# Will this change to a Trainium2 kernel pass its check?

The kernel runs 3 model parts in a row (ast, owsm, falcon3) on the 8 cores of one Trainium2 chip. It is written with Tile and Bass and kept as a source tree under src/, which a build step joins into one file. The check builds it, runs it in the instruction-level simulator with the race detector on, and compares the outputs with a reference. The source before the change passes.

## The change

~~~diff
--- a/src/ast/first.py
+++ b/src/ast/first.py
@@ -50,9 +50,9 @@
         for k in range(KT):
             mm = self.nc.tensor.transpose(self.place(g, k)[1][:, 128 * j:128 * j + 128], s.a["xhats"][:, GROUPS[g][j], 128 * k:128 * k + 128], s.a["ident"][:])
         self.turned[g] = s.pe.step(mm)
-    def gains(self, g):
+    def gains(self, g, tiles=range(KT)):
         s, nc, t = self.s, self.nc, 128 * GROUPS[g][0]
-        for k in range(KT):
+        for k in tiles:
             (b, ps), gain, bias = self.place(g, k), s.cols[0].col("a0g_a", k), s.cols[0].col("a0b_a", k)
             line, out = s.dve if k // 3 >= ON_DVE[g] else s.act, s.a["hallk"][:, k, t:t + 128 * len(GROUPS[g])]
             line.wait(self.turned[g], s.cols[0].ready)
@@ -76,31 +76,33 @@
         return pe.step(mm)
 def run(s, landed, meanwhile):
     f = First(s, landed)
-    x = s.a["xall"][:, 0]
-    s.pe.wait(landed[0])
-    warm.keep(s, 0, 6, x)
+    s.pe.wait(s.zeroed)
+    warm.keep(s, 0, 8, s.a["rows"])
     f.stats(0)
     f.stats(1)
-    s.cols[0].turn(s.ident, 1)
+    biases, row = project.biases(s, 0)
     f.centre(0)
     f.turn(0, 0)
-    warm.keep(s, 0, 3, x)
+    warm.keep(s, 0, 2, s.a["rows"])
+    s.cols[0].turn(s.ident, 1)
     f.stats(2)
     f.centre(1)
     f.turn(0, 1)
-    warm.keep(s, 0, 2, x)
-    f.gains(0)
-    biases, row = project.biases(s, 0)
+    warm.keep(s, 0, 2, s.a["rows"])
+    f.gains(0, range(2))
     f.stats(3)
     f.centre(2)
     f.turn(1, 0)
-    f.keys_and_queries(0)
+    f.gains(0, range(2, 4))
+    f.keys_and_queries(0, range(2))
     f.stats(4)
     f.centre(3)
     f.turn(1, 1)
-    f.gains(1)
+    f.gains(0, range(4, KT))
+    f.keys_and_queries(0, range(2, KT))
     f.centre(4)
     f.turn(2, 0)
+    f.gains(1)
     f.keys_and_queries(1)
     f.gains(2)
     meanwhile()
--- a/src/ast/project.py
+++ b/src/ast/project.py
@@ -8,8 +8,8 @@
 COLUMNS = {QA: ("q", 0), QB: ("q", 128), KA: ("k", 0), KB: ("k", 128)}
 PART = {"q": 0, "k": 192, "v": 384}
 def biases(s, l):
-    _, columns = fold.bias_columns(s, 1, 0, [(f"a{l}b_{n}", lo, [], []) for n, lo in COLUMNS.values()], [s.qrows.ready()])
-    return columns, fold.value_row(s, 1, f"a{l}b_v", 192, [], [])[1]
+    _, columns = fold.bias_columns(s, 1, 0, [(f"a{l}b_{n}", lo, [], []) for n, lo in COLUMNS.values()], [s.qrows.ready()], s.act)
+    return columns, fold.value_row(s, 1, f"a{l}b_v", 192, [], [], s.act)[1]
 def prepare(s, l):
     w = s.stream.get(f"a{l}qkv", s.pe, s.dve)
     norm_bias = [s.cols[0].col16(f"a{l}b_a", k) for k in range(KT)]
--- a/src/common/fold.py
+++ b/src/common/fold.py
@@ -1,6 +1,10 @@
 from concourse import mybir
 ALU = mybir.AluOpType
-def bias_columns(s, bank, at, columns, after):
+def _copy(s, line, out, ps, used):
+    line = line or s.dve
+    line.wait(used)
+    return line.step((s.nc.scalar.copy if line is s.act else s.nc.vector.tensor_copy)(out, ps))
+def bias_columns(s, bank, at, columns, after, line=None):
     nc, pe, n = s.nc, s.pe, len(columns)
     pe.wait(*after)
     s.free.take(pe, of=[bank])
@@ -10,11 +14,10 @@
         for k, w in enumerate(tiles):
             mm = nc.tensor.matmul(ps[:, i:i + 1], w, norm_bias[k], start=False, stop=k == len(tiles) - 1)
     used = pe.step(mm)
-    s.dve.wait(used)
-    done = s.dve.step(nc.vector.tensor_copy(s.a["biases"][:, at:at + n], ps))
+    done = _copy(s, line, s.a["biases"][:, at:at + n], ps, used)
     s.free.give(bank, done)
     return used, done
-def value_row(s, bank, name, n, tiles, norm_bias):
+def value_row(s, bank, name, n, tiles, norm_bias, line=None):
     nc, pe = s.nc, s.pe
     s.free.take(pe, of=[bank])
     ps = s.a.bank(bank, n)
@@ -22,8 +25,7 @@
     for k, w in enumerate(tiles):
         mm = nc.tensor.matmul(ps, norm_bias[k].broadcast_to([128, 128]), w, start=False, stop=k == len(tiles) - 1)
     used = pe.step(mm)
-    s.dve.wait(used)
-    done = s.dve.step(nc.vector.tensor_copy(s.a["vrow"][0:1, 0:n], ps[0:1]))
+    done = _copy(s, line, s.a["vrow"][0:1, 0:n], ps[0:1], used)
     s.free.give(bank, done)
     return used, done
 def gains(s, out, w, columns, after):
--- a/src/common/setup.py
+++ b/src/common/setup.py
@@ -15,29 +15,31 @@
     for c, eps in ((norm.EPS, 1e-5), (norm.EPS6, 1e-6)):
         s.act.wait(s.dve.step(nc.vector.memset(a["stats"][:, c:c + 1], eps)))
     ones = s.dve.step(nc.vector.memset(a["raw"][:, 0, :], 1.0))
-    zeroed = consts.fill(s, s.dve, "qrows")
+    zeroed, s.zeroed = consts.fill(s, s.dve, "qrows"), consts.fill(s, s.dve, "rows")
     s.ident = consts.identity(s, ones)
-    for part in (a["qt"][0:64, 0, 320:640], a["qt"][64:128, 0, 0:320], a["qt"][64:128, 1, 0:320], a["kt"][64:128, 1, :], a["vrow"][:]):
-        s.dve.step(nc.vector.memset(part, 0.0))
+    for part in (a["vrow"][:], a["qt"][:, 0, :], a["qt"][:, 1, 0:320], a["kt"][:, 1, :]):
+        s.filled = s.pool.step(nc.gpsimd.memset(part, 0.0))
+    s.act.wait(s.filled)
     s.core(s.pe)
     s.pe.wait(s.ident)
     s.cols = [Columns(s, s.act, 0, ast_plan.columns(ins), ast_plan.BIAS16)]
     s.qrows = Rows(s, "qrows", s.sp, ast_plan.projection_rows(ins), zeroed)
-    s.stream.allow("a0oB")
+    s.stream.allow("a0qkv")
     s.own = Loads(s.tc, "own")
     s.own.start(nc.sync.dma_start(out=a["y_bf"][0:T, 0:768], in_=ins["ast_x"][bass.ds(s.core(s.sp) * T, T), :]))
     s.stream.allow("a0up3")
     return landed
 def rest(s):
     nc, a, ins = s.nc, s.a, s.ins
-    zeroed = consts.fill(s, s.dve, "rows")
+    s.dve.wait(s.filled)
+    s.pool.wait(s.dve.last())
     consts.fill(s, s.pool, "send")
     s.flip = consts.flip(s)
     s.core(s.pool)
     s.pool.wait(s.own.all())
     s.own = s.pool.step(nc.gpsimd.tensor_copy(a["x"][0:T, 0:768], a["y_bf"][0:T, 0:768]))
     s.free.give("y_bf", s.own)
-    s.rows = Rows(s, "rows", s.sp, ast_plan.rows(ins) + owsm_plan.rows(ins), zeroed)
+    s.rows = Rows(s, "rows", s.sp, ast_plan.rows(ins) + owsm_plan.rows(ins), s.pe.last())
     s.qrows.more(s.sp, owsm_plan.projection_rows(ins))
     s.stream.allow(ast_config.LOADS[0][0])
     s.cols += [Columns(s, s.sp, 1, owsm_plan.columns(ins) + owsm_plan.taps(ins), owsm_plan.BIAS16, 16), Columns(s, s.sp, 2, owsm_plan.merge_taps(ins) + falcon_plan.columns(ins))]
~~~

## Review

The diff moves fills of qt, kt and vrow to the pool engine, keeps warm on rows, splits gains and keys_and_queries by tile, and copies layer 0's biases on act. The first file to read is src/ast/first.py, the hunk with run: which tiles, banks and waits do gains and keys_and_queries use, and does keys_and_queries accept a second argument?

~~~text
$ cat -n src/ast/first.py | sed -n '1,80p'
1	import concourse.bass as bass
2	from concourse import mybir
3	from src.ast import project
4	from src.ast.config import BIAS_BANK, D, HALF, KT, Q
5	from src.common import norm, warm
6	from src.common.arena import C, P
7	from src.common.order import Loads
8	ALU, ACT = mybir.AluOpType, mybir.ActivationFunctionType
9	GROUPS = ((0, 1), (2, 3), (4,))
10	CORES = ((0, 3), (3, 6), (6, 8))
11	BANKS = ((6, 7), (1, 5), (6, 7))
12	ON_DVE = (2, 1, 1)
13	BLOCKS = ((192, 0, 0, 2), (320, 128, 4, 3))
14	ROOT = 10
15	def load(s):
16	    x, marks = s.ins["ast_x"][:, :].rearrange("(i p) f -> p i f", p=P), []
17	    for lo, hi in ((0, 1), (1, 3), (3, 5)):
18	        loads = Loads(s.tc, f"x{lo}")
19	        loads.start(s.nc.sync.dma_start(out=s.a["xall"][:, lo:hi], in_=x[:, lo:hi]))
20	        marks += [loads.all()] * (hi - lo)
21	    return marks
22	class First:
23	    def __init__(self, s, landed):
24	        self.s, self.nc, self.landed = s, s.nc, landed
25	        self.root, self.centred, self.turned, self.ready = {}, {}, {}, {}
26	        self.half = bass.ds((s.core(s.pe) % 2) * HALF, HALF)
27	    def col(self, at, n=1):
28	        return self.s.a["stats"][:, at:at + n]
29	    def stats(self, i):
30	        s, nc, v, act = self.s, self.nc, self.s.dve, self.s.act
31	        v.wait(self.landed[i])
32	        for h in range(2):
33	            mark = v.step(nc.vector.bn_stats(s.a["small"][:, 12 * i + 6 * h:12 * i + 6 * h + 6], s.a["xall"][:, i, 384 * h:384 * h + 384]))
34	        v.wait(mark)
35	        act.wait(v.step(nc.vector.bn_aggr(self.col(2 * i, 2), s.a["small"][:, 12 * i:12 * i + 12])))
36	        act.wait(act.step(nc.scalar.activation(self.col(ROOT + i), self.col(2 * i + 1), ACT.Ln, bias=self.col(norm.EPS))))
37	        self.root[i] = act.step(nc.scalar.activation(self.col(ROOT + i), self.col(ROOT + i), ACT.Exp, scale=-0.5))
38	    def centre(self, i):
39	        s, v = self.s, self.s.dve
40	        v.wait(self.root[i])
41	        self.centred[i] = v.step(self.nc.vector.tensor_scalar(s.a["xhats"][:, i], s.a["xall"][:, i], self.col(2 * i), self.col(ROOT + i), ALU.subtract, ALU.mult))
42	    def place(self, g, k):
43	        n = 128 * len(GROUPS[g])
44	        return BANKS[g][k // 3], self.s.a.bank_bf(BANKS[g][k // 3], 1024)[:, n * (k % 3):n * (k % 3) + n]
45	    def turn(self, g, j):
46	        s = self.s
47	        s.pe.wait(self.centred[GROUPS[g][j]])
48	        if j == 0:
49	            s.free.take(s.pe, of=BANKS[g])
50	        for k in range(KT):
51	            mm = self.nc.tensor.transpose(self.place(g, k)[1][:, 128 * j:128 * j + 128], s.a["xhats"][:, GROUPS[g][j], 128 * k:128 * k + 128], s.a["ident"][:])
52	        self.turned[g] = s.pe.step(mm)
53	    def gains(self, g):
54	        s, nc, t = self.s, self.nc, 128 * GROUPS[g][0]
55	        for k in range(KT):
56	            (b, ps), gain, bias = self.place(g, k), s.cols[0].col("a0g_a", k), s.cols[0].col("a0b_a", k)
57	            line, out = s.dve if k // 3 >= ON_DVE[g] else s.act, s.a["hallk"][:, k, t:t + 128 * len(GROUPS[g])]
58	            line.wait(self.turned[g], s.cols[0].ready)
59	            if line is s.dve:
60	                self.ready[g, k] = line.step(nc.vector.tensor_scalar(out, ps, gain, bias, ALU.mult, ALU.add))
61	            else:
62	                self.ready[g, k] = line.step(nc.scalar.activation(out, ps, ACT.Identity, bias=bias, scale=gain))
63	            s.free.give(b, self.ready[g, k])
64	    def keys_and_queries(self, g, tiles=range(KT), blocks=BLOCKS):
65	        s, a, pe, w = self.s, self.s.a, self.s.pe, self.s.stream.get("a0qkv")
66	        t, n, (c0, c1) = 128 * GROUPS[g][0], 128 * len(GROUPS[g]), CORES[g]
67	        for k in tiles:
68	            pe.wait(self.ready[g, k])
69	            queries = a["hallk"][:, k, :].rearrange("p (c t) -> p c t", c=C)[:, c0:c1, self.half]
70	            for klo, qlo, kb, qb in blocks:
71	                if k == 0 and g != 1:
72	                    s.free.take(pe, of=[kb + g // 2, *([] if g else [qb])])
73	                out = a.bank(kb + t // 512, 512)[:, t % 512:t % 512 + n]
74	                self.nc.tensor.matmul(out, w[:, k, klo:klo + 128], a["hallk"][:, k, t:t + n], start=k == 0 and g != 1, stop=k == KT - 1, skip_group_check=True)
75	                mm = self.nc.tensor.matmul(a.bank(qb, Q)[:, HALF * c0:HALF * c1], w[:, k, qlo:qlo + 128], queries, start=k == 0 and g == 0, stop=k == KT - 1, skip_group_check=True)
76	        return pe.step(mm)
77	def run(s, landed, meanwhile):
78	    f = First(s, landed)
79	    x = s.a["xall"][:, 0]
80	    s.pe.wait(landed[0])
~~~

The lines showed that keys_and_queries takes tiles, that gains gives the bank after every tile and that turn takes banks. The diff waits on s.zeroed, s.filled, s.pool.wait and last(), so how do src/common/order.py lines, semaphores and bank lists behave: what does wait, step, last, give and take do?

~~~text
$ cat -n src/common/order.py | sed -n '1,80p'
1	class Line:
2	    def __init__(self, tc, eng, name):
3	        self.eng, self.sem, self.n, self.seen = eng, tc.alloc_semaphore(name), 0, {}
4	    def step(self, inst):
5	        inst.then_inc(self.sem, 1)
6	        self.n += 1
7	        return self, self.n
8	    def last(self):
9	        return self, self.n
10	    def wait(self, *marks):
11	        for by, n in marks:
12	            if n > self.seen.get(by, 0):
13	                self.eng.wait_ge(by.sem, n)
14	                self.seen[by] = n
15	class Loads:
16	    def __init__(self, tc, name):
17	        self.sem, self.n = tc.alloc_semaphore(name), 0
18	    def start(self, dma):
19	        dma.then_inc(self.sem, 16)
20	        self.n += 16
21	    def all(self):
22	        return self, self.n
23	class Arrival:
24	    def __init__(self, handle):
25	        self.handle, self.sem, self.n = handle, handle.sem, 0
26	    def add(self, n):
27	        self.n += n
28	        return self, self.n
29	class Credits:
30	    def __init__(self):
31	        self.users = {}
32	    def take(self, *lines, of):
33	        for name in of:
34	            marks = self.users.pop(name, ())
35	            for line in lines:
36	                line.wait(*marks)
37	    def give(self, name, *marks):
38	        self.users[name] = [*self.users.get(name, ()), *marks]
~~~

The lines showed that wait compares one counter with a count, last returns the current count, and take pops the marks that give left. The next file is src/common/setup.py from the diff: what precedes the pool memsets, which stream limits are allowed, and where does rest use pool, dve and rows?

~~~text
$ cat -n src/common/setup.py | sed -n '1,60p'
1	from src.ast import config as ast_config
2	from src.ast import first
3	from src.ast import plan as ast_plan
4	from src.common import consts, norm
5	import concourse.bass as bass
6	from src.common.arena import T
7	from src.common.order import Loads
8	from src.common.vectors import Columns, Rows
9	from src.falcon3 import plan as falcon_plan
10	from src.owsm import plan as owsm_plan
11	def begin(s):
12	    nc, a, ins = s.nc, s.a, s.ins
13	    landed = first.load(s)
14	    s.table("natural_log_exp")
15	    for c, eps in ((norm.EPS, 1e-5), (norm.EPS6, 1e-6)):
16	        s.act.wait(s.dve.step(nc.vector.memset(a["stats"][:, c:c + 1], eps)))
17	    ones = s.dve.step(nc.vector.memset(a["raw"][:, 0, :], 1.0))
18	    zeroed = consts.fill(s, s.dve, "qrows")
19	    s.ident = consts.identity(s, ones)
20	    for part in (a["qt"][0:64, 0, 320:640], a["qt"][64:128, 0, 0:320], a["qt"][64:128, 1, 0:320], a["kt"][64:128, 1, :], a["vrow"][:]):
21	        s.dve.step(nc.vector.memset(part, 0.0))
22	    s.core(s.pe)
23	    s.pe.wait(s.ident)
24	    s.cols = [Columns(s, s.act, 0, ast_plan.columns(ins), ast_plan.BIAS16)]
25	    s.qrows = Rows(s, "qrows", s.sp, ast_plan.projection_rows(ins), zeroed)
26	    s.stream.allow("a0oB")
27	    s.own = Loads(s.tc, "own")
28	    s.own.start(nc.sync.dma_start(out=a["y_bf"][0:T, 0:768], in_=ins["ast_x"][bass.ds(s.core(s.sp) * T, T), :]))
29	    s.stream.allow("a0up3")
30	    return landed
31	def rest(s):
32	    nc, a, ins = s.nc, s.a, s.ins
33	    zeroed = consts.fill(s, s.dve, "rows")
34	    consts.fill(s, s.pool, "send")
35	    s.flip = consts.flip(s)
36	    s.core(s.pool)
37	    s.pool.wait(s.own.all())
38	    s.own = s.pool.step(nc.gpsimd.tensor_copy(a["x"][0:T, 0:768], a["y_bf"][0:T, 0:768]))
39	    s.free.give("y_bf", s.own)
40	    s.rows = Rows(s, "rows", s.sp, ast_plan.rows(ins) + owsm_plan.rows(ins), zeroed)
41	    s.qrows.more(s.sp, owsm_plan.projection_rows(ins))
42	    s.stream.allow(ast_config.LOADS[0][0])
43	    s.cols += [Columns(s, s.sp, 1, owsm_plan.columns(ins) + owsm_plan.taps(ins), owsm_plan.BIAS16, 16), Columns(s, s.sp, 2, owsm_plan.merge_taps(ins) + falcon_plan.columns(ins))]
~~~

The memory side is open as well: the diff fills rows, qt, kt and vrow earlier than before or on another engine. Where across src are these four tiles and the tiles qrows and biases named, placed, written and read?

~~~text
$ grep -rnE '"(rows|qt|kt|vrow|qrows|biases)"' src
src/common/warm.py:5:        rows = s.a["qrows"]
src/common/arena.py:17:    ("ident", [P, P], BF), ("flip", [P, P], BF), ("cols", [P, 384], F32), ("cols16", [P, 32], BF), ("rows", [P, 1024], BF), ("qrows", [P, 640], BF),
src/common/arena.py:18:    ("stats", [P, 64], F32), ("small", [P, 64], F32), ("roots", [P, 16], BF), ("rootb", [P, 2, 320], BF), ("biases", [P, 16], F32), ("x", [P, 1024], F32), ("y_bf", [P, 1024], BF),
src/common/arena.py:20:    ("recv", [P, C * 84], BF), ("vrow", [P, 192], BF), ("hidt", [P, 24, T], BF), ("spare", [P, 640], BF),
src/common/arena.py:23:    ("hallk", [P, 6, C * T], BF), ("qt", [P, 2, 640], BF), ("kt", [P, 2, 640], BF), ("v", [P, 5, 192], BF), ("prob", [P, 3, 640], BF), ("probt", [P, 2, 5, P], BF),
src/common/setup.py:18:    zeroed = consts.fill(s, s.dve, "qrows")
src/common/setup.py:20:    for part in (a["qt"][0:64, 0, 320:640], a["qt"][64:128, 0, 0:320], a["qt"][64:128, 1, 0:320], a["kt"][64:128, 1, :], a["vrow"][:]):
src/common/setup.py:25:    s.qrows = Rows(s, "qrows", s.sp, ast_plan.projection_rows(ins), zeroed)
src/common/setup.py:33:    zeroed = consts.fill(s, s.dve, "rows")
src/common/setup.py:40:    s.rows = Rows(s, "rows", s.sp, ast_plan.rows(ins) + owsm_plan.rows(ins), zeroed)
src/common/fold.py:14:    done = s.dve.step(nc.vector.tensor_copy(s.a["biases"][:, at:at + n], ps))
src/common/fold.py:26:    done = s.dve.step(nc.vector.tensor_copy(s.a["vrow"][0:1, 0:n], ps[0:1]))
src/owsm/project.py:22:        g.step(s.nc.gpsimd.memset(s.a["qt"][64 - 64 * h:128 - 64 * h, h, :], 0.0))
src/owsm/project.py:40:    out = a["kt"][:, 0, :].rearrange("p (i c) -> p i c", i=2)
src/owsm/project.py:41:    keys = s.act.step(nc.scalar.activation(out, a.bank(0, 320, 2), ACT.Identity, bias=a["biases"][:, K:K + 1]))
src/owsm/project.py:45:        out = a["qt"][r, h, :].rearrange("p (i c) -> p i c", i=2)
src/owsm/project.py:46:        queries = s.dve.step(nc.vector.tensor_scalar(out, a.bank(2, 320, 2)[r], a["biases"][r, Q:Q + 1], 0.125, ALU.add, ALU.mult))
src/owsm/project.py:68:            nc.tensor.matmul(out, a["ident"][:, 0:1].broadcast_to([128, 128]), a["vrow"][:, 0:128], start=True, stop=False)
src/owsm/attend.py:15:            tiles.append(Tile(a["qt"][:, h, 128 * i:128 * i + 128], a["kt"][:, 0, :], lambda j: a["v"][:, j, 0:128], 128, 5 * h + i, (b, 0), (b, ROOT), ready, bias))
src/ast/project.py:22:    return s.a["biases"][rows, c:c + 1]
src/ast/project.py:46:    out = a["kt"][0:n, block, :].rearrange("p (i c) -> p i c", i=keys.shape[1])
src/ast/project.py:53:        out = a["qt"][rows, block, Q * h:Q * h + Q]
src/ast/project.py:75:            nc.tensor.matmul(out, a["ident"][:, 0:1].broadcast_to([128, 128]), a["vrow"][:], start=True, stop=False)
src/ast/attend.py:16:            tiles.append(Tile(a["qt"][:, b, off + lo:off + lo + n], a["kt"][:, b, :], lambda j, v0=v0: a["v"][:, j, v0:v0 + 128], n, h, (MIX[0], lo), (MIX[1], lo), ready[b]))
~~~

The greps showed that qt and kt are declared at arena.py:23, rows and qrows at line 17 and vrow at line 20, and setup.py:33 filled rows late on dve. Open questions: do rows, qt, kt or vrow share bytes with any other tile that is live during the early fills, and how do the bank views work?

~~~text
$ cat -n src/common/arena.py | sed -n '1,80p'
1	from concourse import mybir
2	BF, F32 = mybir.dt.bfloat16, mybir.dt.float32
3	BASE, END = 16512, 229344
4	P, T, C = 128, 80, 8
5	def size(shape, dtype):
6	    n = 1
7	    for d in shape[1:]:
8	        n *= d
9	    return -(-n * (2 if dtype == BF else 4) // 32) * 32
10	def plan(entries, at):
11	    out = {}
12	    for name, shape, dtype in entries:
13	        out[name] = (at, shape, dtype)
14	        at += size(shape, dtype)
15	    return out, at
16	FIXED, AT = plan([
17	    ("ident", [P, P], BF), ("flip", [P, P], BF), ("cols", [P, 384], F32), ("cols16", [P, 32], BF), ("rows", [P, 1024], BF), ("qrows", [P, 640], BF),
18	    ("stats", [P, 64], F32), ("small", [P, 64], F32), ("roots", [P, 16], BF), ("rootb", [P, 2, 320], BF), ("biases", [P, 16], F32), ("x", [P, 1024], F32), ("y_bf", [P, 1024], BF),
19	    ("xhat", [P, 1024], BF), ("xmine", [P, 8 * T], BF), ("hmine", [P, 8, T], BF), ("yt", [P, 8, T], BF), ("hall", [P, C, 6 * T], BF), ("send", [P, 672], BF),
20	    ("recv", [P, C * 84], BF), ("vrow", [P, 192], BF), ("hidt", [P, 24, T], BF), ("spare", [P, 640], BF),
21	], BASE)
22	ATTEND, ATTEND_END = plan([
23	    ("hallk", [P, 6, C * T], BF), ("qt", [P, 2, 640], BF), ("kt", [P, 2, 640], BF), ("v", [P, 5, 192], BF), ("prob", [P, 3, 640], BF), ("probt", [P, 2, 5, P], BF),
24	], AT)
25	OWSM, OWSM_END = plan([
26	    ("hloc", [P, 8, T], BF), ("aext", [P, 8, 82], BF), ("uext", [P, 8, 86], BF), ("edge", [P, 2, 40], BF), ("edges", [P, 10, 2, 40], BF),
27	    ("valid", [P, 96], BF), ("pick", [P, 2, 96], BF), ("gated", [P, 8, 82], BF), ("pair", [P, 16, 82], BF), ("merged", [P, 16, T], BF),
28	    ("taps", [P, 40, P], BF), ("mtaps", [P, 48, P], BF),
29	], ATTEND_END)
30	OVER = [
31	    plan([("raw", [P, 2, P], F32)], FIXED["hidt"][0]), plan([("u32", [P, 1024], F32)], FIXED["hidt"][0]), plan([("biased", [P, 2, 640], F32)], FIXED["hidt"][0]),
32	    plan([("mixn", [P, 672], BF)], FIXED["send"][0]), plan([("toeplitz", [P, 2, 1152], BF)], OWSM["pair"][0]), plan([("hankel", [P, 2, 1152], BF)], OWSM["mtaps"][0] + 7680),
33	    plan([("stage", [P, 3, P], BF)], OWSM["gated"][0]), plan([("xall", [P, 5, 768], BF)], OWSM["pair"][0]), plan([("xhats", [P, 5, 768], BF)], ATTEND["v"][0]),
34	    plan([("fall", [P, C, 8 * T], BF), ("fh", [P, 16, 96], BF), ("fsilu", [P, 2, 384], F32), ("fhid", [P, 8, 96], BF)], ATTEND["hallk"][0]),
35	    plan([("fpart", [P, 2048], BF), ("fgot", [P, C, 256], BF), ("fres", [P, 256], BF), ("ffin", [P, 256], BF), ("fout", [P, C, 256], BF)], OWSM["taps"][0]),
36	]
37	RING = OWSM_END
38	PLAN = FIXED | ATTEND | OWSM
39	for over, _ in OVER:
40	    PLAN = PLAN | over
41	assert FIXED["hidt"][0] + size([P, 1280], F32) <= AT and OVER[-2][1] <= ATTEND_END and OVER[-1][1] <= OWSM_END
42	class Arena:
43	    def __init__(self, tc):
44	        self.nc = tc.nc
45	        self.slab = self.nc.alloc_sbuf_tensor("arena", [P, (END - self.nc.sbuf_base) // 2 - 64], BF)
46	        self.psum = self.nc.alloc_psum_tensor("banks", [P, 8, 512], F32)
47	        self.t = {name: self.nc.alloc_sbuf_tensor_at(name, shape, dtype, offset=at) for name, (at, shape, dtype) in PLAN.items()}
48	        self.touched = {}
49	    def __getitem__(self, name):
50	        return self.touch(self.t[name])
51	    def touch(self, tensor):
52	        return self.touched.setdefault(tensor.name, tensor)
53	    def bank(self, b, width, n=1):
54	        return self.psum[:, b:b + n, 0:width] if n > 1 else self.psum[:, b, 0:width]
55	    def bank_bf(self, b, width):
56	        return self.psum[:, b, 0:width // 2].bitcast(BF)
~~~

The diff calls warm.keep with the rows tile and drops s.pe.wait(landed[0]) before it, and grep placed qrows at warm.py:5. What does warm.keep read and write, which bank, with what width of its operand, and does it step the PE counter?

~~~text
$ cat -n src/common/warm.py | sed -n '1,40p'
1	def keep(s, bank, n, rows=None):
2	    s.free.take(s.pe, of=[bank])
3	    if rows is None:
4	        s.pe.wait(s.qrows.ready())
5	        rows = s.a["qrows"]
6	    for _ in range(n):
7	        mm = s.nc.tensor.matmul(s.a.bank(bank, 512), rows[:, 0:128], rows[:, 0:512], start=True, stop=True)
8	    s.pe.step(mm)
~~~

The lines of setup.py build Columns and Rows from src/common/vectors.py, and rows now takes the mark s.pe.last() in place of the fill mark. What does Rows wait on before its loads, what does turn of Columns take and write, and in which bank?

~~~text
$ cat -n src/common/vectors.py | sed -n '1,80p'
1	from src.common.arena import P
2	from src.common.order import Loads
3	class Rows:
4	    def __init__(self, s, tile, line, table, zeroed):
5	        self.s, self.name, self.where, self.loads = s, tile, {}, []
6	        line.wait(zeroed)
7	        self.more(line, table)
8	    def more(self, line, table):
9	        loads = Loads(self.s.tc, f"{self.name}{len(self.loads)}")
10	        self.loads.append(loads)
11	        for r, names, n, src, at in table:
12	            for i, name in enumerate(names):
13	                self.where[name] = (r + i * n, at)
14	            loads.start(line.eng.dma_start(out=self.tile()[r:r + n * len(names), at:at + src.shape[-1]], in_=src))
15	    def tile(self):
16	        return self.s.a[self.name]
17	    def ready(self):
18	        return self.loads[-1].all()
19	    def row(self, name, lo, n):
20	        at = self.where[name][1] + lo % 1024
21	        assert at + n <= self.tile().shape[-1]
22	        return self.tile()[:, at:at + n]
23	    def pick(self, name, n, lo=0):
24	        r = self.where[name][0] + lo // 1024
25	        one = self.s.a["ident"][:, r:r + 1]
26	        return one if n == 1 else one.broadcast_to([P, n])
27	class Columns:
28	    def __init__(self, s, line, block, table, also16=(), at16=0):
29	        self.s, self.where, self.block, self.loads, self.at16 = s, {}, block, Loads(s.tc, f"cols{block}"), at16
30	        self.rows = 0
31	        for names, src in table:
32	            k = src.shape[0]
33	            for i, name in enumerate(names):
34	                self.where[name] = 128 * block + self.rows + i * (k // len(names))
35	            self.loads.start(line.eng.dma_start(out=s.a["stage"][self.rows:self.rows + k, block, :], in_=src))
36	            self.rows += k
37	        assert self.rows <= P
38	        self.first16, self.n16 = (self.where[also16[0]], also16[1]) if also16 else (0, 0)
39	    def turn(self, ident, bank):
40	        s, n = self.s, self.rows
41	        out = s.a.bank_bf(bank, P)[:, 0:n]
42	        s.pe.wait(ident, self.loads.all())
43	        s.free.take(s.pe, of=[bank])
44	        s.dve.wait(s.pe.step(s.nc.tensor.transpose(out, s.a["stage"][0:n, self.block, :], s.a["ident"][0:n, 0:n])))
45	        at = slice(128 * self.block, 128 * self.block + n)
46	        self.ready = s.dve.step(s.nc.vector.tensor_copy(s.a["cols"][:, at], out))
47	        if self.n16:
48	            lo = self.first16 - 128 * self.block
49	            self.ready = s.dve.step(s.nc.vector.tensor_copy(s.a["cols16"][:, self.at16:self.at16 + self.n16], out[:, lo:lo + self.n16]))
50	        s.free.give(bank, self.ready)
51	    def col(self, name, k):
52	        at = self.where[name] + k
53	        return self.s.a["cols"][:, at:at + 1]
54	    def col16(self, name, k):
55	        at = self.where[name] + k - self.first16 + self.at16
56	        return self.s.a["cols16"][:, at:at + 1]
~~~

Rows waits one mark, keep steps PE and takes bank 0, turn takes its bank, and xhats starts at v, behind qt and kt. The diff moves layer 0's copies of biases and vrow to act: in src/ast/project.py, which engines write qt and kt, and which read biases and vrow, after which waits?

~~~text
$ cat -n src/ast/project.py | sed -n '1,80p'
1	import concourse.bass as bass
2	from concourse import mybir
3	from src.ast.config import BIAS_BANK, HALF, KT, Q, WARM_BANK, WARM_GATHER
4	from src.common import fold, warm
5	from src.common.arena import C
6	ALU, ACT = mybir.AluOpType, mybir.ActivationFunctionType
7	QA, QB, KA, KB = range(4)
8	COLUMNS = {QA: ("q", 0), QB: ("q", 128), KA: ("k", 0), KB: ("k", 128)}
9	PART = {"q": 0, "k": 192, "v": 384}
10	def biases(s, l):
11	    _, columns = fold.bias_columns(s, 1, 0, [(f"a{l}b_{n}", lo, [], []) for n, lo in COLUMNS.values()], [s.qrows.ready()])
12	    return columns, fold.value_row(s, 1, f"a{l}b_v", 192, [], [])[1]
13	def prepare(s, l):
14	    w = s.stream.get(f"a{l}qkv", s.pe, s.dve)
15	    norm_bias = [s.cols[0].col16(f"a{l}b_a", k) for k in range(KT)]
16	    columns = [(f"a{l}b_{n}", lo, [w[:, k, PART[n] + lo:PART[n] + lo + 128] for k in range(KT)], norm_bias) for n, lo in COLUMNS.values()]
17	    _, biases = fold.bias_columns(s, BIAS_BANK, 0, columns, [s.qrows.ready(), s.cols[0].ready])
18	    used, row = fold.value_row(s, BIAS_BANK, f"a{l}b_v", 192, [w[:, k, 384:576] for k in range(KT)], norm_bias)
19	    s.pe.wait(row)
20	    return fold.gains(s, w, w, [s.cols[0].col(f"a{l}g_a", k) for k in range(KT)], [used]), biases
21	def bias(s, c, rows=slice(0, 128)):
22	    return s.a["biases"][rows, c:c + 1]
23	def keys_and_queries(s, l, got, folded, biases):
24	    nc, a, pe, w = s.nc, s.a, s.pe, s.stream.get(f"a{l}qkv")
25	    hall = a["hall"][:].rearrange("p c (k t) -> p c k t", k=KT)
26	    warm.keep(s, WARM_BANK, WARM_GATHER[l])
27	    half = bass.ds((s.core(pe) % 2) * HALF, HALF)
28	    def keys(i):
29	        return lambda k: hall[:, 4 * i:4 * i + 4, k, :]
30	    products = [(b, lo, rhs) for lo, q, (k0, k1, qb) in ((192, 0, (0, 1, 2)), (320, 128, (4, 5, 3))) for b, lo, rhs in
31	                ((k0, lo, keys(0)), (k1, lo, keys(1)), (qb, q, lambda k: hall[:, :, k, half]))]
32	    s.free.take(pe, of=[b for b, _, _ in products])
33	    pe.wait(folded)
34	    done = {}
35	    for h in range(2):
36	        pe.wait(got[h])
37	        for b, lo, rhs in products:
38	            for k in range(3 * h, 3 * h + 3):
39	                mm = nc.tensor.matmul(a.bank(b, Q), w[:, k, lo:lo + 128], rhs(k), start=k == 0, stop=k == KT - 1)
40	            if h:
41	                done[b] = pe.step(mm)
42	    return [evacuate(s, i, a.bank(4 * i, Q, 2), (done[4 * i + 1], done[2 + i]), biases) for i in range(2)]
43	def evacuate(s, block, keys, done, biases):
44	    nc, a, n, (kb, qb) = s.nc, s.a, (128, 64)[block], ((0, 2), (4, 3))[block]
45	    s.act.wait(done[0], biases)
46	    out = a["kt"][0:n, block, :].rearrange("p (i c) -> p i c", i=keys.shape[1])
47	    copied = s.act.step(nc.scalar.activation(out, keys[0:n], ACT.Identity, bias=bias(s, (KA, KB)[block], slice(0, n))))
48	    for b in (kb, kb + 1):
49	        s.free.give(b, copied)
50	    s.dve.wait(done[1], biases)
51	    for h in range(2 - block):
52	        rows = slice(64 * h, 64 * h + 64)
53	        out = a["qt"][rows, block, Q * h:Q * h + Q]
54	        mark = s.dve.step(nc.vector.tensor_scalar(out, a.bank(qb, Q)[rows], bias(s, (QA, QB)[block], rows), 0.125, ALU.add, ALU.mult))
55	    s.free.give(qb, mark)
56	    return copied, mark
57	def relay(s, got):
58	    nc, a = s.nc, s.a
59	    for h in range(2):
60	        s.pool.wait(got[h])
61	        for i in range(2):
62	            src = a["hall"][:, 4 * i:4 * i + 4].rearrange("p c (k t) -> p k c t", k=KT)[:, 3 * h:3 * h + 3]
63	            mark = s.pool.step(nc.gpsimd.tensor_copy(a["hallk"][:, 3 * h:3 * h + 3].rearrange("p k (c t) -> p k c t", c=C)[:, :, 4 * i:4 * i + 4], src))
64	    return [mark]
65	class Values:
66	    def __init__(self, s, l, relayed):
67	        self.s, self.l, self.relayed, self.marks = s, l, relayed, []
68	    def part(self, i):
69	        s, nc, a, pe = self.s, self.s.nc, self.s.a, self.s.pe
70	        b, n, w = (6, 7, 6)[i], (2, 2, 1)[i], s.stream.get(f"a{self.l}qkv")
71	        pe.wait(*self.relayed)
72	        s.free.take(pe, of=[b])
73	        for j in range(n):
74	            t, out = 128 * (2 * i + j), a.bank(b, 384)[:, 192 * j:192 * j + 192]
75	            nc.tensor.matmul(out, a["ident"][:, 0:1].broadcast_to([128, 128]), a["vrow"][:], start=True, stop=False)
76	            for k in range(KT):
77	                mm = nc.tensor.matmul(out, a["hallk"][:, k, t:t + 128], w[:, k, 384:576], start=False, stop=k == KT - 1)
78	        used = pe.step(mm)
79	        line, copy = ((s.act, nc.scalar.copy), (s.dve, nc.vector.tensor_copy), (s.act, nc.scalar.copy))[i]
80	        line.wait(used)
~~~

The diff adds pool.wait on dve.last() ahead of the send fill and the flip, and fills rows in begin. In src/common/consts.py, what does fill return, do identity and flip share the tile raw, and which engines and waits do they use?

~~~text
$ cat -n src/common/consts.py | sed -n '1,60p'
1	from concourse import mybir
2	from src.common.arena import P
3	ALU = mybir.AluOpType
4	def _diagonal(s, out, pattern, base, ones):
5	    nc, a, v, g = s.nc, s.a, s.dve, s.pool
6	    g.wait(ones)
7	    v.wait(g.step(nc.gpsimd.affine_select(out=a["raw"][:, 1, :], in_=a["raw"][:, 0, :], pattern=pattern, compare_op=ALU.is_equal, fill=0.0, base=base, channel_multiplier=1)))
8	    return v.step(nc.vector.tensor_copy(a[out][:], a["raw"][:, 1, :]))
9	def identity(s, ones):
10	    return _diagonal(s, "ident", [[-1, P]], 0, ones)
11	def flip(s):
12	    return _diagonal(s, "flip", [[1, P]], 1 - P, s.dve.last())
13	def fill(s, line, name, value=0.0):
14	    engine = s.nc.vector if line is s.dve else s.nc.gpsimd
15	    return line.step(engine.memset(s.a[name][:], value))
~~~

The earlier lines of src/ast/first.py ended at line 80, inside run. Where does run call meanwhile, which keys_and_queries, gains and uses of x follow it, and which marks go to the projection that writes qt and kt?

~~~text
$ cat -n src/ast/first.py | sed -n '77,130p'
77	def run(s, landed, meanwhile):
78	    f = First(s, landed)
79	    x = s.a["xall"][:, 0]
80	    s.pe.wait(landed[0])
81	    warm.keep(s, 0, 6, x)
82	    f.stats(0)
83	    f.stats(1)
84	    s.cols[0].turn(s.ident, 1)
85	    f.centre(0)
86	    f.turn(0, 0)
87	    warm.keep(s, 0, 3, x)
88	    f.stats(2)
89	    f.centre(1)
90	    f.turn(0, 1)
91	    warm.keep(s, 0, 2, x)
92	    f.gains(0)
93	    biases, row = project.biases(s, 0)
94	    f.stats(3)
95	    f.centre(2)
96	    f.turn(1, 0)
97	    f.keys_and_queries(0)
98	    f.stats(4)
99	    f.centre(3)
100	    f.turn(1, 1)
101	    f.gains(1)
102	    f.centre(4)
103	    f.turn(2, 0)
104	    f.keys_and_queries(1)
105	    f.gains(2)
106	    meanwhile()
107	    marks = []
108	    for block in range(2):
109	        done = f.keys_and_queries(2, blocks=BLOCKS[block:block + 1])
110	        kb = BLOCKS[block][2]
111	        keys = s.a.psum[:, kb:kb + 2, :].rearrange("p b f -> p (b f)")[:, 0:640].rearrange("p (i c) -> p i c", i=1)
112	        marks.append(project.evacuate(s, block, keys, (done, done), biases))
113	    return marks, [row]
~~~

Evacuate writes kt on act and qt on dve, both behind meanwhile; flip already waits dve.last(). Still open: whether meanwhile is rest, so that dve waits the pool fills before qt, how the changed stream.allow argument orders loads, and whether zeroed or filled is another attribute. Where are these defined and called?

~~~text
$ grep -rnE 'setup\.|first\.run|meanwhile|def allow|stream\.allow|s\.zeroed|s\.filled|\.(zeroed|filled) =|class Stream|project\.biases|LOADS|a0qkv|a0oB|def table|"y_bf"' src
src/schedule.py:27:        self.got, gone = self.s.exchange.gather(self.name, self.rows[:, :], self.s.a["y_bf"][0:T, 0:self.width], "R t d -> S (R t) d", after)
src/schedule.py:28:        self.s.free.give("y_bf", gone)
src/schedule.py:38:    x, halves = s.a["x"], setup.begin(s)
src/schedule.py:46:        setup.rest(s)
src/common/tokens.py:21:        out = a["y_bf"] if last else a["x"]
src/common/tokens.py:23:            s.free.take(s.dve, of=["y_bf"])
src/common/arena.py:18:    ("stats", [P, 64], F32), ("small", [P, 64], F32), ("roots", [P, 16], BF), ("rootb", [P, 2, 320], BF), ("biases", [P, 16], F32), ("x", [P, 1024], F32), ("y_bf", [P, 1024], BF),
src/common/stream.py:11:class Stream:
src/common/stream.py:24:    def allow(self, last, *marks):
src/common/setup.py:26:    s.stream.allow("a0oB")
src/common/setup.py:28:    s.own.start(nc.sync.dma_start(out=a["y_bf"][0:T, 0:768], in_=ins["ast_x"][bass.ds(s.core(s.sp) * T, T), :]))
src/common/setup.py:29:    s.stream.allow("a0up3")
src/common/setup.py:38:    s.own = s.pool.step(nc.gpsimd.tensor_copy(a["x"][0:T, 0:768], a["y_bf"][0:T, 0:768]))
src/common/setup.py:39:    s.free.give("y_bf", s.own)
src/common/setup.py:42:    s.stream.allow(ast_config.LOADS[0][0])
src/common/state.py:16:    def table(self, name):
src/owsm/norm.py:7:    y = s.a["y_bf"][0:T]
src/owsm/norm.py:17:    y = a["y_bf"][0:T]
src/owsm/norm.py:48:    s.pool.step(nc.gpsimd.tensor_copy(a["x"][0:T, 0:768], a["y_bf"][0:T, 0:768]))
src/owsm/norm.py:49:    return s.pool.step(nc.gpsimd.tensor_copy(a["x"][0:T, 768:1024], a["y_bf"][0:T, 0:256]))
src/owsm/config.py:4:LOADS = ("mup2", "gate2")
src/owsm/layer.py:2:from src.owsm.config import LOADS
src/owsm/layer.py:10:    s.stream.allow(LOADS[0], unit_marks[0])
src/owsm/layer.py:20:    s.stream.allow(LOADS[1], s.exchange.left("scatter_o"))
src/ast/first.py:65:        s, a, pe, w = self.s, self.s.a, self.s.pe, self.s.stream.get("a0qkv")
src/ast/first.py:77:def run(s, landed, meanwhile):
src/ast/first.py:93:    biases, row = project.biases(s, 0)
src/ast/first.py:106:    meanwhile()
src/ast/config.py:4:LOADS = [("a0down0", "a1up1"), ("a1down5", "out1")]
src/ast/layer.py:2:from src.ast.config import LOADS
src/ast/layer.py:5:        ready, relayed = first.run(s, halves, others[0])
src/ast/layer.py:10:        s.stream.allow(LOADS[l][0], s.pe.last())
src/ast/layer.py:13:    s.stream.allow(LOADS[l][1], s.exchange.left(f"scatter_a{l}"))
src/ast/feed.py:9:def run(s, l, halves, meanwhile, each):
src/ast/feed.py:15:    meanwhile()
src/falcon3/norm.py:8:    nc, a, y = s.nc, s.a, s.a["y_bf"][0:T]
src/falcon3/hidden.py:8:    s.stream.allow(LAST, s.pe.last())
~~~

The grep showed run called with others[0] (ast/layer.py:5), rest at schedule.py:46, allow at stream.py:24, and no attribute zeroed or filled in src before the change. Two points remain: does others[0] contain rest, and how does Stream in stream.py walk its loads up to the allowed name, with which waits and on which queue?

~~~text
$ grep -rnE 'others|setup\.rest|    def (before|other|get|allow|__init__\(self, (s|tc), (order|table|plan|loads|line|eng|ins))|^    def (first|early|start|begin|rest|meanwhile)|while |\.order\b|self\.(next|names|slots|issued|ring|queue|holes|pending|started|todo|table|plan)\b|line\.eng\.dma|eng\.dma_start|break$' src
src/schedule.py:45:    def first():
src/schedule.py:46:        setup.rest(s)
src/schedule.py:55:        others = [bias if l else first, nothing if l else columns, lambda: diagonals(l)]
src/schedule.py:57:        halves = ast_layer.run(s, l, x, halves, others, each)
src/common/section.py:3:def section(s, name, others=()):
src/common/section.py:10:        for sem, value, tensors in others:
src/common/stream.py:2:from src.common.order import Loads
src/common/stream.py:16:        self.next, self.limit, self.gates, self.marks, self.used, self.tile, self.landed = 0, 0, {}, {}, [], {}, {}
src/common/stream.py:24:    def allow(self, last, *marks):
src/common/stream.py:29:        while self.next < self.limit and self.pieces[self.next].need <= len(self.used):
src/common/stream.py:30:            p, lane = self.pieces[self.next], self.lanes[self.next % LANES]
src/common/stream.py:31:            self.sp.wait(lane.all(), *self.gates.pop(self.next, ()), *self.used[p.need - 1:p.need] if p.need else ())
src/common/stream.py:36:            self.next += 1
src/common/stream.py:37:    def get(self, name, *lines):
src/common/stream.py:46:        while len(self.used) in self.marks:
src/common/order.py:2:    def __init__(self, tc, eng, name):
src/common/order.py:18:    def start(self, dma):
src/common/setup.py:7:from src.common.order import Loads
src/common/state.py:2:from src.common.order import Credits, Line
src/common/state.py:4:    def __init__(self, tc, ins, outs):
src/common/state.py:17:        self.nc.scalar.preload_act_table_set(name + "_and_others")
src/common/vectors.py:2:from src.common.order import Loads
src/common/vectors.py:14:            loads.start(line.eng.dma_start(out=self.tile()[r:r + n * len(names), at:at + src.shape[-1]], in_=src))
src/common/vectors.py:28:    def __init__(self, s, line, block, table, also16=(), at16=0):
src/common/vectors.py:35:            self.loads.start(line.eng.dma_start(out=s.a["stage"][self.rows:self.rows + k, block, :], in_=src))
src/common/attention.py:86:            while self.open:
src/common/exchange.py:1:from src.common.order import Arrival
src/owsm/positions.py:3:from src.common.order import Loads
src/ast/first.py:7:from src.common.order import Loads
src/ast/layer.py:3:def run(s, l, x, halves, others, each):
src/ast/layer.py:5:        ready, relayed = first.run(s, halves, others[0])
src/ast/layer.py:8:        others[0]()
src/ast/layer.py:14:    others[1]()
src/ast/layer.py:16:    return feed.run(s, l, out, others[2], each)
src/build.py:26:    while todo:
src/build.py:48:        self.names, self.modules, self.drop, self.edits, self.strong, self.futures = {}, {}, [], [], set(), []
src/build.py:64:                        self.names[a.asname or a.name] = (n.module, a.name, n.lineno)
src/build.py:68:        self.imports = list(dict.fromkeys([m for m, _, _ in self.names.values()] + list(self.modules.values())))
src/build.py:73:        if name not in self.names:
src/build.py:75:        module, there, line = self.names[name]
(42 lines in all)
~~~

The grep showed first at schedule.py:45-46 calls rest, line 55 puts it in others[0] for layer 0, and stream.py:29-36 issues pieces in order, with waits on lanes, gates and used pieces. Lane setup, stream.get and the scheduler itself remain unread. Does the changed kernel pass, with the fills ordered through act, dve and PE as the lines suggest?

## Verdict

1. The diff fills rows early, moves the qt, kt and vrow fills from dve to pool (those of qt and kt with wider ranges), copies layer 0's biases and vrow on act, and splits group 0.
2. Fills against writes: for qt and vrow, the fills and layer 0's writes were both on dve before. Now act waits s.filled in begin, ahead of the vrow copy and kt (project.py:45-47). dve waits it in rest, which first.py:106 runs before evacuate writes qt (schedule.py:45-55). order.py:2-14 gives each line its own counter, so the last pool count covers all four fills. xhats starts at v, behind qt and kt (arena.py:23,33).
3. rows: PE waits s.zeroed, warm.keep steps PE (warm.py:8), and sp waits pe.last() before the loads (vectors.py:6), so fill and reads precede them.
4. Readers of biases wait its mark (project.py:45,50); Values waits row (project.py:71) before reading vrow.
5. Bank 1 passes from biases to cols.turn to turn(1,0) by give and take. turn(2,0) follows the last part of gains(0), so banks 6 and 7 carry every mark. keys_and_queries waits ready per tile, and group 0 ends before group 1.
6. Deadlock weighs most: engine waits name earlier steps, and flip already waited on dve.last(). The shorter first allow leaves the stream order unchanged (stream.py:29-36). Lanes, get and the scheduler are unread, so a cycle there stays open but unlikely.

Forecast: passes.

## The check

~~~text
tile_stack_ast_owsm_falcon3.py: 45 modules, 1641 lines
Relative error of output 0 in the simulator: 4.370e-03
Relative error of output 1 in the simulator: 5.423e-03
Relative error of output 2 in the simulator: 6.230e-03
1 passed
~~~

## What the pass rests on

The kernel passed. The pe.wait on s.zeroed is likely a no-op, since setup.py waits the later dve count of ident; act.wait(s.filled) looks like the wait on which the vrow copy rests. How does lib/concourse decide a race: by semaphore order alone or by simulated time?

~~~text
$ grep -rnE 'RaceCondition|race_detect|happens.before|vector.clock|detect_race' lib/concourse
(library or docs, not printed)
~~~

The other side is whether act picks up a pool count by another way before it writes vrow. Which lines of src wait on a pool step, on act or through dve, PE or sp?

~~~text
$ grep -rnE 's\.pool|gpsimd|filled|act\.wait' src
src/schedule.py:30:        self.s.pool.wait(self.got)
src/schedule.py:31:        self.s.nc.gpsimd.drain().then_inc(self.home, 1)
src/common/norm.py:9:    act.wait(after)
src/common/norm.py:10:    act.wait(act.step(nc.scalar.activation(col(s, at + 1), col(s, at), ACT.Ln, bias=col(s, eps))))
src/common/section.py:7:        lines = (s.pe, s.act, s.dve, s.pool)
src/common/setup.py:16:        s.act.wait(s.dve.step(nc.vector.memset(a["stats"][:, c:c + 1], eps)))
src/common/setup.py:21:        s.filled = s.pool.step(nc.gpsimd.memset(part, 0.0))
src/common/setup.py:22:    s.act.wait(s.filled)
src/common/setup.py:34:    s.dve.wait(s.filled)
src/common/setup.py:35:    s.pool.wait(s.dve.last())
src/common/setup.py:36:    consts.fill(s, s.pool, "send")
src/common/setup.py:38:    s.core(s.pool)
src/common/setup.py:39:    s.pool.wait(s.own.all())
src/common/setup.py:40:    s.own = s.pool.step(nc.gpsimd.tensor_copy(a["x"][0:T, 0:768], a["y_bf"][0:T, 0:768]))
src/common/state.py:8:        engines = {"pe": nc.tensor, "act": nc.scalar, "dve": nc.vector, "pool": nc.gpsimd, "sp": nc.sync}
src/common/consts.py:5:    nc, a, v, g = s.nc, s.a, s.dve, s.pool
src/common/consts.py:7:    v.wait(g.step(nc.gpsimd.affine_select(out=a["raw"][:, 1, :], in_=a["raw"][:, 0, :], pattern=pattern, compare_op=ALU.is_equal, fill=0.0, base=base, channel_multiplier=1)))
src/common/consts.py:14:    engine = s.nc.vector if line is s.dve else s.nc.gpsimd
src/common/attention.py:35:        s.act.wait(self.top[t], *([self.turned[t - 3]] if t >= 3 else []))
src/common/attention.py:75:        s.act.wait(rooted)
src/common/exchange.py:10:        self.s.pool.wait(*after)
src/common/exchange.py:12:        return got.add(inc), sent.add(nc.gpsimd.remote_dma_broadcast_local_sem_inc)
src/common/exchange.py:20:        self.s.pool.wait(*[(e, e.n) for e in (*self.sent.values(), *self.got.values()) if e.n])
src/owsm/norm.py:47:    s.pool.wait(*after)
src/owsm/norm.py:48:    s.pool.step(nc.gpsimd.tensor_copy(a["x"][0:T, 0:768], a["y_bf"][0:T, 0:768]))
src/owsm/norm.py:49:    return s.pool.step(nc.gpsimd.tensor_copy(a["x"][0:T, 768:1024], a["y_bf"][0:T, 0:256]))
src/owsm/edges.py:8:    nc, g = s.nc, s.pool
src/owsm/edges.py:9:    g.step(nc.gpsimd.memset(s.a["edges"][:], 0.0))
src/owsm/edges.py:10:    g.step(nc.gpsimd.memset(s.a["valid"][:], 1.0))
src/owsm/edges.py:11:    return g.step(nc.gpsimd.memset(s.a["edge"][:], 1.0))
src/owsm/edges.py:13:    nc, a, g = s.nc, s.a, s.pool
src/owsm/edges.py:17:        g.step(nc.gpsimd.tensor_copy(e[:, :, 0:EDGE], a["uext"][:, :, u:u + EDGE]))
src/owsm/edges.py:18:        mark = g.step(nc.gpsimd.tensor_copy(e[:, :, EDGE:EDGE + 1], a["aext"][:, :, t:t + 1]))
src/owsm/edges.py:21:    nc, a, g = s.nc, s.a, s.pool
src/owsm/edges.py:26:        g.step(nc.gpsimd.tensor_copy(a["uext"][:, :, u:u + EDGE], e[:, :, 0:EDGE]))
src/owsm/edges.py:27:        g.step(nc.gpsimd.tensor_copy(a["aext"][:, :, t:t + 1], e[:, :, EDGE:EDGE + 1]))
src/owsm/edges.py:28:        mark = g.step(nc.gpsimd.tensor_copy(a["valid"][:, t:t + 1], slot[:, 0, FLAG:FLAG + 1]))
src/owsm/edges.py:31:        mark = g.step(nc.gpsimd.tensor_scalar(a["pick"][:, i, 0:WIN], a["valid"][:, 0:WIN], s.rows.pick(name, 1), None, ALU.mult))
src/owsm/mlp.py:37:        s.act.wait(marks[i])
src/owsm/project.py:17:    g = s.pool
(59 lines in all)
~~~

The lines named the race detector's exceptions in race_detector.pyi:41-54 but not whether time counts; the pool lines shown (40 of 59) give setup.py:22 as the wait of act on the fills, and consts.py:7 passes dve an earlier pool count. Without setup.py:22, does the vrow copy on act collide with the pool memset?

The line s.act.wait(s.filled) in setup.py:22 orders the pool memset of all of vrow before the act copy of the value bias into row 0, and the memset of kt block 1 before the keys that act writes there. Before the copy, act waits a PE count; PE waits ident and qrows, and dve has by then only the earlier pool count of affine_select. Without the line nothing read orders the memset of vrow with the copy, so the race detector should raise RaceCondition, even where the memset finishes first in time.

~~~diff
--- a/src/common/setup.py
+++ b/src/common/setup.py
@@ -19,7 +19,6 @@
     s.ident = consts.identity(s, ones)
     for part in (a["vrow"][:], a["qt"][:, 0, :], a["qt"][:, 1, 0:320], a["kt"][:, 1, :]):
         s.filled = s.pool.step(nc.gpsimd.memset(part, 0.0))
-    s.act.wait(s.filled)
     s.core(s.pe)
     s.pe.wait(s.ident)
     s.cols = [Columns(s, s.act, 0, ast_plan.columns(ins), ast_plan.BIAS16)]
~~~

Data race: RaceCondition on the vrow tile between the pool memset and the act copy of the value bias in fold.py, likely raised when the copy runs, before any outputs are compared.

~~~text
tile_stack_ast_owsm_falcon3.py: 45 modules, 1640 lines
E   concourse.bass_interp.WorkerRaceCondition: Worker process crashed during simulation: 1 (exit code 1), 2 (exit code 1), 3 (exit code 1), 4 (exit code 1), 5 (exit code 1), 8 (exit code 1)
E   Worker 1 raised bass_rust.RaceCondition: Single-core race (core 0)
E   WRITE(timed_kernel/vrow_114) without proper synchronization with prior op WRITE(timed_kernel/vrow_114) which is Pool instruction #7, but this WRITE is only synchronized with Pool instructions through #6.
E   Prior Instruction I-173 :  PL Memset out=[dt.bfloat16@timed_kernel/vrow_114_set:[[192, 128], [1, 192]]] mode=Const constant=0  update:S[pool]++1 layer=timed_kernel
E   Current Instruction I-253 : ACT TensorCopy wait:S[pe]>=3 out=[dt.bfloat16@timed_kernel/vrow_114_set:[[192, 1], [1, 192]]] in=[dt.float32@banks_set+512:[[4096, 1], [1, 192]]]  update:S[act]++1 layer=timed_kernel
E   Prior WRITE AP: PhysicalAccessPattern(ap=[[192, 128], [1, 192]], offset=0, dtype=dt.bfloat16, dynamic_ap_info=None, memref='timed_kernel/vrow_114', memsetref='timed_kernel/vrow_114_set', shape_register=None, bass_ap=None)
E   Current WRITE AP: PhysicalAccessPattern(ap=[[192, 1], [1, 192]], offset=0, dtype=dt.bfloat16, dynamic_ap_info=None, memref='timed_kernel/vrow_114', memsetref='timed_kernel/vrow_114_set', shape_register=None, bass_ap=None)
E   Shadow view of prior WRITE:22
E   Shadow view of current WRITE:74
E   Prior Instruction Traceback:
E     File "test_sim_stack_ast_owsm_falcon3.py", line 1161, in test_tile_stack_ast_owsm_falcon3
E       _rtest()
E     File "test_sim_stack_ast_owsm_falcon3.py", line 867, in test_tile_stack_ast_owsm_falcon3
E       _ret = tile_stack_ast_owsm_falcon3_kernel(tc, ins, outs)
E     File "src/main.py:9, in tile_stack_ast_owsm_falcon3_kernel
E       schedule__run(tc, ins, outs)
E     File "src/schedule.py:70, in schedule__run
E       halves, made, clean = schedule__ast(s)
E     File "src/schedule.py:38, in schedule__ast
E       x, halves = s.a["x"], common_setup__begin(s)
E     File "src/common/setup.py:21, in common_setup__begin
E       s.filled = s.pool.step(nc.gpsimd.memset(part, 0.0))
E   Current Instruction Traceback:
E     File "test_sim_stack_ast_owsm_falcon3.py", line 1161, in test_tile_stack_ast_owsm_falcon3
E       _rtest()
E     File "test_sim_stack_ast_owsm_falcon3.py", line 867, in test_tile_stack_ast_owsm_falcon3
E       _ret = tile_stack_ast_owsm_falcon3_kernel(tc, ins, outs)
E     File "src/main.py:9, in tile_stack_ast_owsm_falcon3_kernel
E       schedule__run(tc, ins, outs)
E     File "src/schedule.py:70, in schedule__run
E       halves, made, clean = schedule__ast(s)
E     File "src/schedule.py:57, in schedule__ast
E       halves = ast_layer__run(s, l, x, halves, others, each)
E     File "src/ast/layer.py:5, in ast_layer__run
E       ready, relayed = ast_first__run(s, halves, others[0])
E     File "src/ast/first.py:83, in ast_first__run
E       biases, row = ast_project__biases(s, 0)
E     File "src/ast/project.py:12, in ast_project__biases
E       return columns, common_fold__value_row(s, 1, f"a{l}b_v", 192, [], [], s.act)[1]
E     File "src/common/fold.py:28, in common_fold__value_row
...
E     File "src/common/fold.py:6, in common_fold___copy
E       return line.step((s.nc.scalar.copy if line is s.act else s.nc.vector.tensor_copy)(out, ps))
E   caused by RuntimeError: in instruction I-253: OpDebugInfo(OpDebugInfoData { op_name: None, tensorizer_id: None, filename: Some("tile_stack_ast_owsm_falcon3.py"), lineno: Some(311), bass_funcname: Some("common_fold___copy"), kernel_name: Some("test_tile_stack_ast_owsm_falcon3:timed_kernel"), 
E   (The other workers' errors are in this exception's `raised`, and on stderr.)
1 failed
~~~

## Why

In src/common/setup.py the change moves the zero fill of vrow from dve to pool, and src/common/fold.py lets act copy layer 0's value bias into row 0 of that tile. The line s.act.wait(s.filled) makes act wait for the pool count of the last of the four fills before that copy. With the line the kernel passed; with it alone removed, worker 1 raised RaceCondition: the act copy wrote vrow ordered with Pool only through instruction #6, while the memset was #7. The runs do not isolate the fills of qt and kt, the pe.last() mark for rows, dve.wait(s.filled) or the split of group 0. To carry away: the fill of vrow and layer 0's copy into it held with both on dve, held on pool and act with that wait, and failed on pool and act without it.

Read before the verdict: src/ast/first.py:1-80, src/common/order.py:1-80, src/common/setup.py:1-60, src/common/arena.py:1-80, src/common/warm.py:1-40, src/common/vectors.py:1-80, src/ast/project.py:1-80, src/common/consts.py:1-60, src/ast/first.py:77-130.
